# Will this change to a Trainium2 kernel pass its check?

The kernel runs 3 model parts in a row (pe, gru, lumina) on the 8 cores of one Trainium2 chip. It is written with Tile and Bass and kept as a source tree under src/, which a build step joins into one file. The check builds it, runs it in the instruction-level simulator with the race detector on, and compares the outputs with a reference. The source before the change passes.

## The change

~~~diff
--- a/src/gru/section.py
+++ b/src/gru/section.py
@@ -10,7 +10,7 @@
 BIASES = ((), (), (), (0, 1), (2, 3), (4,))
 def section(tc, a, t, k, ins, stream, tk):
     nc = tc.nc
-    s = Sems(tc, "g", own="ho yg yl yu lw fs dw fin", pe="pb pr pz pn pl pu dn fm bt yr", act="r z n da rl rp yc", dve="dv h t1 t2 zh on hb hm fy y st fi fo hr rs lf")
+    s = Sems(tc, "g", own="ho yg pl yu fs dw fin", pe="pb pr pz pn pu dn fm bt yr", act="r z n da rl rp yc", dve="dv h t1 t2 zh on hb hm fy y st fi fo hr rs lf lw yl")
     done = {}
     a.used.clear()
     with tc.tile_critical(name="gru", done=done):
@@ -71,11 +71,14 @@
         s.dn.up(mlp.spread_e(nc, a, t, stream, tk))
         s.dn.wait(nc.scalar, len(FREES) + 1)
         mlp.store_scale(nc, a, t, s)
+        s.fs.wait(nc.sync, 1)
+        for part in (1, 2):
+            tk["lw_o"] += l_load.w_o(nc, t, ins, stream, part)
         fold.second_half(nc, t, s, stream, tk, range(3, 6))
         s.bt.wait(nc.vector, 1)
         s.fs.up(fold.store(nc, a, t))
         mlp.finish_e(nc, a, t, s)
-        early = [(s.yg, ["y_g"]), (s.ho, ["hn_own"]), (s.yl, [0]), (s.yu, ["gyl", 1]), (s.lw, ["lwqkv"]), (s.fs, ["lbias", "lbv", "lwraw"]), (s.dw, ["w_down", "lw_oa"])]
+        early = [(s.yg, ["y_g"]), (s.ho, ["hn_own"]), (s.yu, ["gyl", 0, 1]), (s.fs, ["lwqkv", "lbias", "lbv", "lwraw"]), (s.dw, ["w_down"])]
         close(nc, a, s, done, "dve act pe pool", early)
 def loads(nc, t, s, ins, stream, tk):
     sp = nc.sync
--- a/src/lumina/load.py
+++ b/src/lumina/load.py
@@ -22,13 +22,14 @@
     k["lg"] += [stream.load(sp, t["lgp"][:, 64 * j : 64 * j + 64], ins[f"lumina_g_{x}n"][:].partition_broadcast(1)) for j, x in enumerate("qk")]
     k["lcs"] = [x for j, name in enumerate(("lumina_cos", "lumina_sin")) for x in rope.load(stream, sp, ins[name], t["lcs"], j, ((0, 2),))]
     return k
-def mlp_down(nc, t, ins, stream):
+def mlp_down(nc, t, ins, stream, half):
     w = ins["lumina_w_down"].rearrange("(r p m) n -> p r (m n)", r=8, m=4)
     out = t["lw_down"][:, :, :].rearrange("p (r m) n -> p r (m n)", r=8)
-    return {"lw_down": [stream.load(nc.sync, out[:, 4 * i : 4 * i + 4, :], w[:, 4 * i : 4 * i + 4, :]) for i in range(2)]}
+    four = slice(4 * half, 4 * half + 4)
+    return stream.load(nc.sync, out[:, four, :], w[:, four, :])
 def own_mod5(nc, t, every, pid):
     flat = every.rearrange("r o f -> (r o f)")[5 * c.D : 6 * c.D].unsqueeze(0)
-    nc.sync.dma_start(out=t["lm5row"][:, :], in_=flat[:, bass.ds(pid * 192, 192)])
+    nc.sync.dma_start(out=t["lm5row"][:, :], in_=flat[:, bass.ds(pid % 4 * 384, 384)])
 def gate_up(nc, t, ins, stream, i):
     name, m = ("gate", "up")[i % 2], i // 2
     w = ins["lumina_w_" + name].rearrange("(p c) n -> p c n", c=c.K)
@@ -36,8 +37,8 @@
 def w_o(nc, t, ins, stream, part):
     w = ins["lumina_w_o"].rearrange("(s d) n -> d s n", d=192)
     if part < 2:
-        return [stream.load(nc.sync, t["lw_oa"][:, i, :], w[0:128, i, :], max_dma_last_dim=SHORT) for i in range(4 * part, 4 * part + 4)]
-    return [stream.load((nc.sync, nc.gpsimd)[odd], t["lw_ob"][64 * odd : 64 * odd + 64, :, :], w[128:192, odd::2, :]) for odd in range(2)]
+        return [stream.load(nc.sync, t[f"lw_o{part}"][:, i, :], w[0:128, 4 * part + i, :], max_dma_last_dim=SHORT) for i in range(4)]
+    return [stream.load((nc.sync, nc.scalar)[odd], t["lw_ob"][64 * odd : 64 * odd + 64, :, :], w[128:192, odd::2, :]) for odd in range(2)]
 def rows(nc, t, every, stream):
     flat = every.rearrange("r o f -> (r o f)")[2 * c.D : 5 * c.D]
     return {"mod_rows": [stream.load(nc.sync, t["lmods"][:, 0:3, :], flat.rearrange("(j g f) -> g j f", j=3, g=4))]}
--- a/src/lumina/mlp.py
+++ b/src/lumina/mlp.py
@@ -3,15 +3,16 @@
 from src.lumina import config as c
 AF = mybir.ActivationFunctionType
 ALU = mybir.AluOpType
-PIECES = range(8)
+CHUNKS, STEPS = range(4), range(8)
+OUT, HALF = 384, 192
 def wires(tc):
     left = tc.alloc_semaphore("hid_left")
-    return [Wire(tc, f"hid{j}", left) for j in PIECES]
+    return [Wire(tc, f"hid{m}", left) for m in CHUNKS]
 def hidden(nc, a, t, s, stream, tk, k):
     if k == 0:
         for ticket in tk["lw_gu"]:
             stream.need(nc.tensor, ticket)
-    u, m = k // 4, k % 4
+    m, u = k // 2, k % 2
     s.sg.wait(nc.tensor, k - 1)
     s.hd.wait(nc.tensor, k - 1)
     for i, name in enumerate(("lw_gate", "lw_up")):
@@ -19,32 +20,34 @@
         for ch in range(c.K):
             last = nc.tensor.matmul(out, lhsT=t[name][:, ch, m::4], rhs=t["lh2_all"][:, :, ch, 16 * u : 16 * u + 16], start=ch == 0, stop=ch == c.K - 1)
         s.pg.up(last)
-def gate(t, k):
-    return t["lsg"][:, k % 4, 128 * (k // 4) : 128 * (k // 4) + 128]
 def silu(nc, a, t, s, k):
     s.pg.wait(nc.scalar, 2 * k + 1)
-    s.sg.up(nc.scalar.activation(gate(t, k), a.bank(2 * (k % 2), 128), AF.Silu))
+    s.sg.up(nc.scalar.activation(t["lsg"][:, k, :], a.bank(2 * (k % 2), 128), AF.Silu))
 def multiply(nc, a, t, s, k):
+    m, u = k // 2, k % 2
     s.sg.wait(nc.vector, k + 1)
     s.pg.wait(nc.vector, 2 * k + 2)
-    s.hd.up(nc.vector.tensor_tensor(out=t["lhid"][:, k, :], in0=a.bank(2 * (k % 2) + 1, 128), in1=gate(t, k), op=ALU.mult))
-def send(nc, t, s, wire, k):
-    s.hd.wait(nc.gpsimd, k + 1)
-    wire.put(nc, t["lhid_all"][:, k, :, :], t["lhid"][:, k, :], repeat="R p f -> S p R f")
-def down(nc, a, t, s, stream, tk, wire, k):
+    four = lambda x: x.unsqueeze(1).broadcast_to([128, 4, 128])
+    s.hd.up(nc.vector.tensor_tensor(out=t["lhid"][:, m, 4 * u : 4 * u + 4, :], in0=four(a.bank(2 * (k % 2) + 1, 128)), in1=four(t["lsg"][:, k, :]), op=ALU.mult))
+def send(nc, t, s, wire, m):
+    s.hd.wait(nc.gpsimd, 2 * m + 2)
+    wire.put(nc, t["lhid_all"][:, m, :, :], t["lhid"][:, m, :, :], rearrange="R p S f -> S p R f")
+def down(nc, a, t, s, stream, tk, wire, m):
     for ticket in tk["lw_down"]:
         stream.need(nc.tensor, ticket)
     wire.need(nc.tensor)
-    m = k % 4
-    for r in range(8):
-        last = nc.tensor.matmul(a.bank(4 + k // 4, 192), lhsT=t["lhid_all"][:, k, r, :], rhs=t["lw_down"][:, 4 * r + m, :], start=m + r == 0, stop=m + r == 10)
-    if m == 3:
-        s.pd.up(last)
-def finish(nc, a, t, s, u, x):
+    parts = ((0, OUT),) if m < 3 else ((0, HALF), (HALF, HALF))
+    for at, w in parts:
+        for r in range(8):
+            last = nc.tensor.matmul(a.bank(4, w, at=at), lhsT=t["lhid_all"][:, m, r, :], rhs=t["lw_down"][:, 4 * r + m, at : at + w], start=m + r == 0, stop=m + r == 10, skip_group_check=True)
+        if m == 3:
+            s.pd.up(last)
+def finish(nc, a, t, s, x):
     v = nc.vector
-    s.pd.wait(v, s.pd.count())
-    if u == 0:
-        x.need(v)
-    s.yt.wait(v, s.yt.up(v.tensor_tensor(out=t["lyt"][:, :], in0=a.bank(4 + u, 192), in1=t["lm5"][:, :], op=ALU.mult)))
-    s.y.up(v.tensor_tensor(out=t[f"ly{u}"][:, :], in0=t["lx_all"][:, u, :], in1=t["lyt"][:, :], op=ALU.add))
+    x.need(v)
+    for h in range(2):
+        cols = slice(HALF * h, HALF * h + HALF)
+        s.pd.wait(v, h + 1)
+        s.yt.wait(v, s.yt.up(v.tensor_tensor(out=t["lyt"][:, cols], in0=a.bank(4, HALF, at=HALF * h), in1=t["lm5"][:, cols], op=ALU.mult)))
+        s.y.up(v.tensor_tensor(out=t["ly"][:, cols], in0=t["lx_all"][:, cols], in1=t["lyt"][:, cols], op=ALU.add))
 
--- a/src/lumina/mod.py
+++ b/src/lumina/mod.py
@@ -54,7 +54,7 @@
     s.mr.up(nc.scalar.copy(t[f"mod{2 + i}"][:, :], a.bank(5 + i, c.W)))
 def spread_own(nc, a, t, s):
     s.m1.wait(nc.tensor, 1)
-    s.mp.up(nc.tensor.matmul(a.bank(6, 192), lhsT=t["lone"][:, :], rhs=t["lm5row"][:, :], start=True, stop=True))
+    s.mp.up(nc.tensor.matmul(a.bank(6, c.W), lhsT=t["lone"][:, :], rhs=t["lm5row"][:, :], start=True, stop=True))
     s.mp.wait(nc.scalar, s.mp.count())
-    s.mr.up(nc.scalar.copy(t["lm5"][:, :], a.bank(6, 192)))
+    s.mr.up(nc.scalar.copy(t["lm5"][:, :], a.bank(6, c.W)))
 
--- a/src/lumina/out.py
+++ b/src/lumina/out.py
@@ -1,11 +1,11 @@
 from src.common.first import to_first
-from src.lumina import config as c
-HALF, COLS = c.D // 2, c.D // 8
-def send(tc, t, u, body):
-    out = t[f"lout{u}"]
-    to_first(tc, [(lambda rank: out[:, COLS * rank : COLS * rank + COLS], t[f"ly{u}"][:, :])], [out[:, :]], f"y2_{u}", body)
-def store(nc, t, out, u, here):
+from src.lumina.mlp import OUT
+def send(tc, t, body):
+    outs = t["lout0"], t["lout1"]
+    place = lambda rank: outs[rank // 4][:, OUT * (rank % 4) : OUT * (rank % 4) + OUT]
+    to_first(tc, [(place, t["ly"][:, :])], [x[:, :] for x in outs], "y2", body)
+def store(nc, t, out, here):
     rows = out.rearrange("(n p) d -> p n d", n=2)
-    nc.sync.dma_start(out=rows[:, u, 0:HALF], in_=t[f"lout{u}"][:, 0:HALF], cond=here[0])
-    nc.scalar.dma_start(out=rows[:, u, HALF:], in_=t[f"lout{u}"][:, HALF:], cond=here[1])
+    for u, queue in enumerate((nc.sync, nc.scalar)):
+        queue.dma_start(out=rows[:, u, :], in_=t[f"lout{u}"][:, :], cond=here[u])
 
--- a/src/lumina/plan.py
+++ b/src/lumina/plan.py
@@ -26,16 +26,21 @@
     "lwqkv": ("D", 31744, (128, 6, 576), BF),
 }
 PLAN = {
-    "lw_oa": ("A", 0, (128, 8, 1536), BF),
-    "lw_ob": ("A", 24576, (128, 4, 1536), BF),
+    "lw_o0": ("A", 0, (128, 4, 1536), BF),
+    "lw_o1": ("B", 27648, (128, 4, 1536), BF),
+    "lw_ob": ("B", 39936, (128, 4, 1536), BF),
     "lw_gate": ("B", 0, (128, 12, 512), BF),
     "lw_up": ("B", 12288, (128, 12, 512), BF),
-    "lw_down": ("A", 36864, (128, 32, 192), BF),
-    "lxs": ("A", 49152, (32, 8, 192), F32),
-    "lout1": ("A", 55296, (128, 1536), BF),
+    "lw_down": ("A", 36864, (128, 32, 384), BF),
+    "lout1": ("A", 61440, (128, 1536), BF),
     "lmods": ("C", 0, (4, 4, 384), F32),
     "lgroup": ("C", 6144, (4, 128), F32),
     "lone": ("C", 6656, (1, 128), F32),
+    "lm5row": ("C", 7168, (1, 384), F32),
+    "lrb": ("C", 8704, (128, 4, 32), BF),
+    "lperm": ("C", 8960, (128, 128), F32),
+    "lxs": ("C", 9472, (128, 384), F32),
+    "lyt": ("C", 11008, (128, 384), F32),
     "mod2": ("D", 4096, (128, 384), F32),
     "mod3": ("D", 5632, (128, 384), F32),
     "mod4": ("D", 7168, (128, 384), F32),
@@ -59,21 +64,17 @@
     "lnmT": ("A", 54432, (128, 256), BF),
     "lrc": ("A", 54944, (128, 3, 256), F32),
     "lsend": ("A", 58016, (128, 8, 2, 32), BF),
-    "lrecv": ("B", 43008, (128, 8, 2, 32), BF),
-    "lrb": ("A", 60064, (128, 4, 32), BF),
-    "lmodh": ("B", 27648, (128, 384), F32),
-    "lh2": ("B", 29184, (128, 384), BF),
-    "lh2_own": ("B", 29952, (128, 12, 32), BF),
-    "lh2_all": ("B", 30720, (128, 8, 12, 32), BF),
-    "lsg": ("B", 36864, (128, 4, 256), F32),
-    "lhid": ("B", 40960, (128, 8, 128), BF),
-    "lhid_all": ("B", 44032, (128, 8, 8, 128), BF),
+    "lrecv": ("B", 52224, (128, 8, 2, 32), BF),
+    "lh2_all": ("A", 12288, (128, 8, 12, 32), BF),
+    "lsg": ("A", 18432, (128, 8, 128), F32),
+    "lhid": ("A", 22528, (128, 4, 8, 128), BF),
+    "lmodh": ("A", 30720, (128, 384), F32),
+    "lh2": ("A", 32256, (128, 384), BF),
+    "lh2_own": ("A", 33024, (128, 12, 32), BF),
+    "lhid_all": ("B", 44032, (128, 4, 8, 128), BF),
     "lout0": ("B", 60416, (128, 1536), BF),
-    "ly0": ("B", 63488, (128, 192), BF),
-    "ly1": ("B", 63872, (128, 192), BF),
-    "lyt": ("B", 64256, (128, 192), F32),
-    "lx_all": ("B", 24576, (128, 2, 192), F32),
-    "lm5": ("B", 26112, (128, 192), F32),
-    "lm5row": ("B", 26880, (1, 192), F32),
+    "ly": ("B", 63488, (128, 384), BF),
+    "lx_all": ("B", 24576, (128, 384), F32),
+    "lm5": ("B", 26112, (128, 384), F32),
 }
 
--- a/src/lumina/proj.py
+++ b/src/lumina/proj.py
@@ -12,7 +12,7 @@
         if i == 8:
             s.rb.wait(nc.tensor, 1)
         left = t["lrecv"][:, i, 0, :] if i < 8 else t["lrb"][:, i - 8, :]
-        w = t["lw_oa"][:, i, :] if i < 8 else t["lw_ob"][:, i - 8, :]
+        w = t[("lw_o0", "lw_o1", "lw_ob")[i // 4]][:, i % 4, :]
         for g in range(4):
             last = nc.tensor.matmul(a.bank(0, c.W, rows=slice(32 * g, 32 * g + 32)), lhsT=left, rhs=w[:, c.W * g : c.W * g + c.W], start=i == 0, stop=i == 11, skip_group_check=True)
     s.pj.up(last)
@@ -24,9 +24,13 @@
     s.xt.wait(v, 1)
     s.xm.up(v.tensor_tensor(out=t["lxm"][:, :], in0=t["gyl"][:, :], in1=t["lt32"][:, :], op=ALU.add))
     s.xm.wait(v, 1)
-def unfold(nc, t, s):
-    s.xm.wait(nc.scalar, 1)
-    s.rp.wait(nc.scalar, 1)
-    for g in range(4):
-        s.xs.up(nc.scalar.copy(t["lxs"][:, 2 * g : 2 * g + 2, :].rearrange("p s f -> p (s f)"), t["lxm"][32 * g : 32 * g + 32, :]))
+def permutation(nc, t, k, s):
+    cut = lambda x, pattern: x.rearrange(pattern, g=4, t=2)
+    s.pr.up(nc.vector.tensor_copy(cut(t["lperm"][:, :], "p (t g i) -> p t g i"), cut(k.ident32[:, :], "p (g t i) -> p t g i")))
+def deal(nc, a, t, s):
+    s.pr.wait(nc.tensor, 1)
+    s.xm.wait(nc.tensor, 1)
+    s.px.up(nc.tensor.matmul(a.bank(7, c.W), lhsT=t["lperm"][:, :], rhs=t["lxm"][:, :], start=True, stop=True))
+    s.px.wait(nc.scalar, 1)
+    s.xs.up(nc.scalar.copy(t["lxs"][:, :], a.bank(7, c.W)))
 
--- a/src/lumina/sections.py
+++ b/src/lumina/sections.py
@@ -9,8 +9,6 @@
     a.used.clear()
     with tc.tile_critical(name="lumina_attention", done=done):
         tk |= load.rows(nc, t, every, stream)
-        for part in (1, 2):
-            tk["lw_o"] += load.w_o(nc, t, ins, stream, part)
         rows.need(nc.tensor)
         for j in range(3):
             qkv.project(nc, a, t, s, j)
@@ -60,15 +58,16 @@
         close(nc, a, s, done, "act pe", [(s.yp, ["gyp"])])
 def project(tc, a, t, k, ins, stream, tk, heads):
     nc = tc.nc
-    s = Sems(tc, "lo", own="ho xs fin", pe="pj fm mp", act="rl rp mr", dve="rb m4 xt xm st fi fo hs hr m1")
+    s = Sems(tc, "lo", own="ho xs fin", pe="pj fm mp px", act="rl rp mr", dve="rb m4 xt xm st fi fo hs hr m1 pr")
     done = {}
     a.used.clear()
     with tc.tile_critical(name="lumina_projection", done=done):
         heads.need(nc.vector, nc.tensor)
         heads.need(nc.sync)
-        tk |= load.mlp_down(nc, t, ins, stream)
+        tk["lw_down"] = [load.mlp_down(nc, t, ins, stream, 0)]
         proj.pair_up(nc, t, s)
         s.m1.up(nc.vector.memset(t["lone"][:, :], 1.0))
+        proj.permutation(nc, t, k, s)
         proj.project(nc, a, t, s, stream, tk)
         proj.add(nc, a, t, s, stream, tk)
         ln.stats(nc, t, s, t["lxm"][:, :])
@@ -77,36 +76,26 @@
         ln.rstd(nc, t, k, s)
         ln.normalize_second(nc, t, s)
         ln.turn(nc, s, t["lh2_own"][:, :, :], t["lh2"][:, :])
-        proj.unfold(nc, t, s)
+        proj.deal(nc, a, t, s)
         mod.spread_own(nc, a, t, s)
-        warm(nc, a, t, 8)
+        warm(nc, a, t, 8, 5)
         close(nc, a, s, done, "dve pe act", [(s.ho, ["lh2_own"]), (s.xs, ["lxs"])])
-def first_tile(tc, a, t, k, stream, tk, rows, pieces, x):
+def last(tc, a, t, k, ins, stream, tk, rows, chunks, x):
     nc = tc.nc
     s = Sems(tc, "lm", own="hd y fin", pe="pg pd", act="sg", dve="yt")
     done = {}
     a.used.clear()
-    with tc.tile_critical(name="lumina_mlp_0", done=done):
-        rows.need(nc.tensor)
-        for i in range(8):
+    with tc.tile_critical(name="lumina_mlp", done=done):
+        rows.need(nc.tensor, nc.sync)
+        tk["lw_down"].append(load.mlp_down(nc, t, ins, stream, 1))
+        for i in mlp.STEPS:
             mlp.hidden(nc, a, t, s, stream, tk, i)
             mlp.silu(nc, a, t, s, i)
             mlp.multiply(nc, a, t, s, i)
-        for j in mlp.PIECES:
-            mlp.send(nc, t, s, pieces[j], j)
-        for j in range(4):
-            mlp.down(nc, a, t, s, stream, tk, pieces[j], j)
-        mlp.finish(nc, a, t, s, 0, x)
-        done[(pieces[0].left, sum(wire.n for wire in pieces))] = []
-        close(nc, a, s, done, "dve act pe", [(s.y, ["ly0"])])
-def second_tile(tc, a, t, k, stream, tk, pieces, x):
-    nc = tc.nc
-    s = Sems(tc, "ln", own="y fin", pe="pd", dve="yt")
-    done = {}
-    a.used.clear()
-    with tc.tile_critical(name="lumina_mlp_1", done=done):
-        for j in range(4, 8):
-            mlp.down(nc, a, t, s, stream, tk, pieces[j], j)
-        mlp.finish(nc, a, t, s, 1, x)
-        close(nc, a, s, done, "dve pe", [(s.y, ["ly1"])])
+        for m in mlp.CHUNKS:
+            mlp.send(nc, t, s, chunks[m], m)
+            mlp.down(nc, a, t, s, stream, tk, chunks[m], m)
+        mlp.finish(nc, a, t, s, x)
+        done[(chunks[0].left, sum(wire.n for wire in chunks))] = []
+        close(nc, a, s, done, "dve act pe", [(s.y, ["ly"])])
 
--- a/src/main.py
+++ b/src/main.py
@@ -1,9 +1,9 @@
 from src.schedule import run
 MESH = ("core_a", "core_b", "hbm")
 def input_shard_spec():
-    cols = {n: (None, MESH) for n in ("pe_w_q", "pe_w_k", "pe_w_v", "lumina_w_mod", "lumina_w_q", "lumina_w_k", "lumina_w_v", "lumina_w_gate", "lumina_w_up", "lumina_w_down")}
+    cols = {n: (None, MESH) for n in ("pe_w_q", "pe_w_k", "pe_w_v", "lumina_w_mod", "lumina_w_q", "lumina_w_k", "lumina_w_v", "lumina_w_gate", "lumina_w_up")}
     vecs = {n: (MESH,) for n in ("pe_b_q", "pe_b_k", "pe_b_v", "lumina_b_mod")}
-    return cols | vecs | {"gru_h0": (MESH, None)}
+    return cols | vecs | {"gru_h0": (MESH, None), "lumina_w_down": (None, MESH[1:])}
 def tile_stack_pe_gru_lumina_kernel(tc, ins, outs):
     run(tc, ins, outs)
 
--- a/src/schedule.py
+++ b/src/schedule.py
@@ -32,7 +32,7 @@
     tc.no_sync_barrier()
     stream = Stream(tc)
     rows, heads, rows2, x = (exchange.Wire(tc, n) for n in ("rows", "heads", "rows2", "x"))
-    pieces = mlp.wires(tc)
+    chunks = mlp.wires(tc)
     def before_mix():
         tk = front.section(tc, a, t, k, ins, stream)
         tc.no_sync_barrier()
@@ -70,14 +70,12 @@
     to_first(tc, gru_out.sends(t, y1), [y1[:, :]], "y1")
     tc.no_sync_barrier()
     sections.project(tc, a, t, k, ins, stream, tk, heads)
-    nc.sync.dma_start(out=outs[1][:, :], in_=y1[:, :], cond=pid == 0, max_dma_last_dim=2048)
     tc.no_sync_barrier()
     rows2.send(tc, (t["lh2_all"][:, :, :, :], t["lh2_own"][:, :, :]), repeat="R p q i -> S p R q i")
-    x.send(tc, *((t["lx_all"][:, u, :], t["lxs"][16 * u : 16 * u + 16, :, :]) for u in range(2)), rearrange="R j S f -> S (R j) f")
+    x.send(tc, (t["lx_all"][:, :], t["lxs"][:, :]), rearrange="R (S i) f -> S (R i) f")
     tc.no_sync_barrier()
-    l_out.send(tc, t, 0, lambda: sections.first_tile(tc, a, t, k, stream, tk, rows2, pieces, x))
+    l_out.send(tc, t, lambda: sections.last(tc, a, t, k, ins, stream, tk, rows2, chunks, x))
     tc.no_sync_barrier()
-    l_out.send(tc, t, 1, lambda: sections.second_tile(tc, a, t, k, stream, tk, pieces, x))
-    for u in range(2):
-        l_out.store(nc, t, outs[2], u, (pid == 0, pid_act == 0))
+    nc.sync.dma_start(out=outs[1][:, :], in_=y1[:, :], cond=pid == 0, max_dma_last_dim=2048)
+    l_out.store(nc, t, outs[2], (pid == 0, pid_act == 0))
 
~~~

## Review

The diff moves or adds many tiles in src/lumina/plan.py, for example lw_o1 and lw_ob into region B, lh2_all, lsg and lhid into region A, and lperm and lxs into region C. From that hunk: which lumina tiles lie in each region before the change, at which offsets, and does the file declare who may share bytes?

~~~text
$ cat -n src/lumina/plan.py | sed -n '1,80p'
1	from src.common.arena import BF, F32, I32
2	EARLY = {
3	    "w_mod": ("A", 0, (128, 12, 1152), BF),
4	    "modv": ("D", 14336, (65, 384), F32),
5	    "bmod": ("D", 64512, (65, 384), BF),
6	    "lvrow": ("D", 18688, (12, 128), BF),
7	    "condb": ("D", 18944, (128, 12), BF),
8	    "lwraw": ("C", 0, (128, 3, 12, 192), BF),
9	    "lgrow": ("C", 13824, (3, 128), BF),
10	    "lcs": ("C", 14080, (128, 2, 2, 32), BF),
11	    "lcsdup": ("C", 14336, (128, 2, 2, 128), BF),
12	    "modrow": ("D", 42112, (4, 768), F32),
13	    "cosL": ("C", 15872, (128, 256), BF),
14	    "sinL": ("D", 18944, (128, 256), BF),
15	    "scaleT": ("D", 15392, (128, 12), F32),
16	    "modb": ("D", 15680, (128, 12), BF),
17	    "lbias": ("D", 3904, (128, 16), F32),
18	    "lgv": ("D", 3968, (128, 4), F32),
19	    "lraw": ("D", 4000, (128, 12), F32),
20	    "lmv": ("D", 4064, (128, 4), F32),
21	    "lbv": ("D", 64512, (1, 192), BF),
22	    "lgp": ("D", 64256, (1, 128), BF),
23	    "lgs": ("D", 3008, (1, 4), BF),
24	    "lsb": ("D", 2944, (128, 4), F32),
25	    "lflag": ("D", 2976, (1, 1), I32),
26	    "lwqkv": ("D", 31744, (128, 6, 576), BF),
27	}
28	PLAN = {
29	    "lw_oa": ("A", 0, (128, 8, 1536), BF),
30	    "lw_ob": ("A", 24576, (128, 4, 1536), BF),
31	    "lw_gate": ("B", 0, (128, 12, 512), BF),
32	    "lw_up": ("B", 12288, (128, 12, 512), BF),
33	    "lw_down": ("A", 36864, (128, 32, 192), BF),
34	    "lxs": ("A", 49152, (32, 8, 192), F32),
35	    "lout1": ("A", 55296, (128, 1536), BF),
36	    "lmods": ("C", 0, (4, 4, 384), F32),
37	    "lgroup": ("C", 6144, (4, 128), F32),
38	    "lone": ("C", 6656, (1, 128), F32),
39	    "mod2": ("D", 4096, (128, 384), F32),
40	    "mod3": ("D", 5632, (128, 384), F32),
41	    "mod4": ("D", 7168, (128, 384), F32),
42	    "lt32": ("D", 10240, (128, 384), F32),
43	    "lxm": ("D", 11776, (128, 384), F32),
44	    "lh1": ("D", 15872, (128, 192), BF),
45	    "hn_own": ("D", 27520, (128, 6, 32), BF),
46	    "hn_all": ("D", 22528, (128, 8, 6, 32), BF),
47	    "hn2": ("A", 37248, (128, 6, 256), BF),
48	    "lqg": ("A", 40320, (128, 3, 256), BF),
49	    "lsq": ("A", 41856, (128, 3, 256), BF),
50	    "lq0": ("A", 43392, (128, 3, 256), BF),
51	    "lrs": ("A", 44928, (128, 3, 256), BF),
52	    "ltmp": ("A", 46464, (128, 3, 256), BF),
53	    "lrope": ("A", 48000, (128, 3, 256), BF),
54	    "lk2": ("A", 49536, (64, 256), BF),
55	    "lV": ("A", 50048, (128, 2, 320), BF),
56	    "lP": ("A", 51328, (128, 3, 2, 256), BF),
57	    "lln": ("A", 60416, (128, 768), F32),
58	    "lnmx": ("A", 54400, (128, 4), BF),
59	    "lnmT": ("A", 54432, (128, 256), BF),
60	    "lrc": ("A", 54944, (128, 3, 256), F32),
61	    "lsend": ("A", 58016, (128, 8, 2, 32), BF),
62	    "lrecv": ("B", 43008, (128, 8, 2, 32), BF),
63	    "lrb": ("A", 60064, (128, 4, 32), BF),
64	    "lmodh": ("B", 27648, (128, 384), F32),
65	    "lh2": ("B", 29184, (128, 384), BF),
66	    "lh2_own": ("B", 29952, (128, 12, 32), BF),
67	    "lh2_all": ("B", 30720, (128, 8, 12, 32), BF),
68	    "lsg": ("B", 36864, (128, 4, 256), F32),
69	    "lhid": ("B", 40960, (128, 8, 128), BF),
70	    "lhid_all": ("B", 44032, (128, 8, 8, 128), BF),
71	    "lout0": ("B", 60416, (128, 1536), BF),
72	    "ly0": ("B", 63488, (128, 192), BF),
73	    "ly1": ("B", 63872, (128, 192), BF),
74	    "lyt": ("B", 64256, (128, 192), F32),
75	    "lx_all": ("B", 24576, (128, 2, 192), F32),
76	    "lm5": ("B", 26112, (128, 192), F32),
77	    "lm5row": ("B", 26880, (1, 192), F32),
78	}
~~~

The plan file gives a region, byte offset and shape per tile; it does not say who else lies there. From its numbers the new lw_o1 and lw_ob take B 27648 to 52224, and lrecv takes B 52224 to 53248. Hazards: earlier B tiles under the w_o loads; remote writes to lrecv, lh2_all and lhid_all; lm5row and lrb over lwraw in C; lw_down over lsend and lln. From the src/gru/section.py hunk: where do fs, lw and yl stand?

~~~text
$ cat -n src/gru/section.py | sed -n '1,80p'
1	from src.common.sems import Sems, close
2	from src.gru import config as c
3	from src.gru import drive, load, out, recur
4	from src.lumina import fold, ln
5	from src.lumina import load as l_load
6	from src.pe import mlp
7	FREES = (5,)
8	FIRST_HALVES = ((), (), (0,), (1, 2), (3, 4), (5,))
9	SECOND_HALVES = ((), (), (), (0,), (1,), (2,))
10	BIASES = ((), (), (), (0, 1), (2, 3), (4,))
11	def section(tc, a, t, k, ins, stream, tk):
12	    nc = tc.nc
13	    s = Sems(tc, "g", own="ho yg yl yu lw fs dw fin", pe="pb pr pz pn pl pu dn fm bt yr", act="r z n da rl rp yc", dve="dv h t1 t2 zh on hb hm fy y st fi fo hr rs lf")
14	    done = {}
15	    a.used.clear()
16	    with tc.tile_critical(name="gru", done=done):
17	        e = iter(range(mlp.M))
18	        for b in range(6):
19	            drive.all_rows(nc, a, t, s, stream, tk, b)
20	        for step in range(c.STEPS):
21	            for gate in (0, 2, 1):
22	                if step == 0:
23	                    drive.share(nc, a, t, s, stream, tk, 0, gate)
24	                recur.state_share(nc, a, t, s, stream, tk, step, gate)
25	            if step + 1 < c.STEPS:
26	                drive.share(nc, a, t, s, stream, tk, step + 1, 0)
27	                down_e(nc, a, t, s, e, 1)
28	                for gate in (2, 1):
29	                    drive.share(nc, a, t, s, stream, tk, step + 1, gate)
30	            if step == 0:
31	                mlp.turn_back(nc, a, t, k, s)
32	            else:
33	                down_e(nc, a, t, s, e, 2)
34	            bias = fold.biases(nc, a, t, stream, tk, BIASES[step])
35	        s.bt.up(bias)
36	        out.last(nc, a, t, s, stream, tk)
37	        nc.scalar.preload_act_table_set("sigmoid_and_others")
38	        for b in (1, 3, 5):
39	            drive.store_all(nc, a, t, s, b)
40	        for step in range(c.STEPS):
41	            recur.gates(nc, a, t, s, step)
42	            if step == 0:
43	                mlp.store_rows(nc, a, t, s, 0)
44	            fold.first_half(nc, t, s, stream, tk, FIRST_HALVES[step])
45	        nc.scalar.preload_act_table_set("natural_log_exp_and_others")
46	        drive.first_state(nc, t, s, stream, tk)
47	        for b in (0, 2, 4):
48	            drive.store_all(nc, a, t, s, b)
49	        for step in range(c.STEPS):
50	            recur.products(nc, a, t, s, step)
51	            recur.next_state(nc, t, s, step)
52	            if step == 0:
53	                mlp.store_rows(nc, a, t, s, 1)
54	                loads(nc, t, s, ins, stream, tk)
55	            if step == 4:
56	                out.residual(nc, t, s, stream, tk)
57	            fold.second_half(nc, t, s, stream, tk, SECOND_HALVES[step])
58	        out.add_last(nc, a, t, s)
59	        s.yl.wait(nc.vector, 1)
60	        ln.stats(nc, t, s, t["gy4"][:, :])
61	        down_e(nc, a, t, s, e, 3)
62	        ln.mix(nc, a, t, k, s, 2)
63	        down_e(nc, a, t, s, e, 6)
64	        ln.unmix(nc, a, t, s, 2)
65	        ln.rstd(nc, t, k, s)
66	        ln.normalize(nc, t, s, t["lh1"][:, :], t["gy4"][:, :])
67	        ln.turn(nc, s, t["hn_own"][:, :, :], t["lh1"][:, :])
68	        out.unfold(nc, a, t, s)
69	        out.store_unfolded(nc, a, t, s)
70	        s.dw.up(down_e(nc, a, t, s, e, mlp.M))
71	        s.dn.up(mlp.spread_e(nc, a, t, stream, tk))
72	        s.dn.wait(nc.scalar, len(FREES) + 1)
73	        mlp.store_scale(nc, a, t, s)
74	        fold.second_half(nc, t, s, stream, tk, range(3, 6))
75	        s.bt.wait(nc.vector, 1)
76	        s.fs.up(fold.store(nc, a, t))
77	        mlp.finish_e(nc, a, t, s)
78	        early = [(s.yg, ["y_g"]), (s.ho, ["hn_own"]), (s.yl, [0]), (s.yu, ["gyl", 1]), (s.lw, ["lwqkv"]), (s.fs, ["lbias", "lbv", "lwraw"]), (s.dw, ["w_down", "lw_oa"])]
79	        close(nc, a, s, done, "dve act pe pool", early)
80	def loads(nc, t, s, ins, stream, tk):
~~~

In src/gru/section.py the hunk puts the two w_o loads after mlp.store_scale at line 73 and before fold.second_half at line 74, with fs raised at line 76 by fold.store. The early list at line 78 changes its names too. The diff uses a.bank and tiles of t, and plan line 1 imports its data types from src.common.arena: how does that file place tiles and how does it treat names?

~~~text
$ cat -n src/common/arena.py | sed -n '1,80p'
1	from concourse import mybir
2	BF = mybir.dt.bfloat16
3	F32 = mybir.dt.float32
4	I32 = mybir.dt.int32
5	SIZE = {BF: 2, F32: 4, I32: 4}
6	REGIONS = {"A": (0, 65536), "B": (65536, 65536), "C": (131072, 16384), "D": (147456, 65344)}
7	TOTAL = 212800
8	BANK = 512
9	class Tensors(dict):
10	    def __init__(self, used):
11	        super().__init__()
12	        self.used = used
13	    def __getitem__(self, name):
14	        self.used.add(name)
15	        return super().__getitem__(name)
16	class Arena:
17	    def __init__(self, nc):
18	        self.nc = nc
19	        base = -(-nc.sbuf_base // 32) * 32
20	        self.slab = nc.alloc_sbuf_tensor("arena_slab", [128, TOTAL], mybir.dt.uint8)
21	        self.base = base
22	        self.pairs = [nc.alloc_psum_tensor(f"banks{2 * i}{2 * i + 1}", [128, 2 * BANK], F32) for i in range(4)]
23	        self.used = set()
24	        self.t = Tensors(self.used)
25	    def place(self, plan):
26	        for name, (region, offset, shape, dtype) in plan.items():
27	            start, room = REGIONS[region]
28	            size = SIZE[dtype]
29	            for n in shape[1:]:
30	                size *= n
31	            assert offset % 32 == 0 and offset + size <= room, (name, offset, size, room)
32	            assert name not in self.t, name
33	            self.t[name] = self.nc.alloc_sbuf_tensor_at(name, list(shape), dtype, offset=self.base + start + offset)
34	        return self.t
35	    def bank(self, i, cols=BANK, rows=slice(0, 128), at=0):
36	        start = BANK * (i % 2) + at
37	        assert start + cols <= 2 * BANK
38	        self.used.add(i // 2)
39	        return self.pairs[i // 2][rows, start : start + cols]
40	    def bank_bf(self, i, cols=2 * BANK, rows=slice(0, 128), at=0):
41	        return self.bank(i, cols // 2, rows, at // 2).bitcast(BF)
42	    def whole(self, *names):
43	        out = []
44	        for n in names:
45	            x = self.pairs[n] if isinstance(n, int) else dict.__getitem__(self.t, n)
46	            out.append(x[tuple(slice(None) for _ in x.shape)])
47	        return out
48	    def touched(self, *but):
49	        names = [n for n in self.used if n not in but]
50	        return self.whole(*sorted(names, key=str))
~~~

src/common/arena.py lines 25 to 34 place each tile at region start plus offset with no check on overlap, and line 36 to 39 give a bank of 512 columns and record the pair only in used. Nothing in these lines orders accesses to shared bytes. Following the placement call of the new plan offsets: which tiles not starting with l lie in regions A, B and C, at which offsets?

~~~text
$ grep -rnE '"[^l"][A-Za-z0-9_]*": \("[ABC]"' src
src/pe/plan.py:3:    "x": ("A", 0, (128, 10, 1024), BF),
src/pe/plan.py:4:    "hT": ("A", 20480, (128, 8, 1280), BF),
src/pe/plan.py:5:    "wraw": ("A", 40960, (128, 3, 8, 128), BF),
src/pe/plan.py:6:    "wqkv": ("A", 47104, (128, 3, 8, 128), BF),
src/pe/plan.py:7:    "hrow0": ("A", 53248, (128, 1024), BF),
src/pe/plan.py:8:    "hrow1": ("A", 55296, (128, 1024), BF),
src/pe/plan.py:10:    "qk0": ("A", 57344, (128, 2, 1280), BF),
src/pe/plan.py:11:    "csrow": ("A", 62464, (128, 2, 10, 32), BF),
src/pe/plan.py:12:    "w_down": ("A", 0, (128, 32, 1024), BF),
src/pe/plan.py:13:    "w_up0": ("B", 0, (128, 8, 2048), BF),
src/pe/plan.py:14:    "w_up1": ("B", 32768, (128, 8, 2048), BF),
src/pe/plan.py:15:    "w_o": ("C", 0, (128, 8, 1024), BF),
src/gru/plan.py:3:    "w_in": ("B", 0, (128, 6, 2304), BF),
src/gru/plan.py:4:    "w_back": ("B", 27648, (128, 6, 2304), BF),
src/gru/plan.py:5:    "gw_o": ("B", 55296, (128, 6, 768), BF),
src/lumina/plan.py:3:    "w_mod": ("A", 0, (128, 12, 1152), BF),
src/lumina/plan.py:13:    "cosL": ("C", 15872, (128, 256), BF),
src/lumina/plan.py:47:    "hn2": ("A", 37248, (128, 6, 256), BF),
~~~

The list shows w_back at B 27648 with 6 times 2304 times 2, that is 27648 bytes, so up to 55296, under lw_o1, lw_ob and lrecv; w_down and w_in in A and B too. The diff also moves pl to own and lw and yl to the dve list. Following those names: which engines raise and wait s.fs, s.lw, s.yl, s.pl, s.dn, s.bt and s.lf, and who names lw_oa, w_back or own_mod5?

~~~text
$ grep -rnE 's\.(fs|lw|yl|pl|dn|bt|lf|yu)\.|w_back"|own_mod5|lw_oa|lw_ob' src
src/pe/mlp.py:30:    s.dn.up(last)
src/pe/mlp.py:35:    s.dn.wait(nc.vector, i + 1)
src/gru/recur.py:14:                stream.need(pe, tk["w_back"][q // 2])
src/gru/recur.py:18:            last = pe.matmul(out, lhsT=state[:, q, :], rhs=t["w_back"][:, q, at + c.W * g : at + c.W * g + c.W],
src/gru/section.py:35:        s.bt.up(bias)
src/gru/section.py:59:        s.yl.wait(nc.vector, 1)
src/gru/section.py:71:        s.dn.up(mlp.spread_e(nc, a, t, stream, tk))
src/gru/section.py:72:        s.dn.wait(nc.scalar, len(FREES) + 1)
src/gru/section.py:75:        s.bt.wait(nc.vector, 1)
src/gru/section.py:76:        s.fs.up(fold.store(nc, a, t))
src/gru/section.py:78:        early = [(s.yg, ["y_g"]), (s.ho, ["hn_own"]), (s.yl, [0]), (s.yu, ["gyl", 1]), (s.lw, ["lwqkv"]), (s.fs, ["lbias", "lbv", "lwraw"]), (s.dw, ["w_down", "lw_oa"])]
src/gru/section.py:89:    s.dn.wait(sp, 1)
src/gru/section.py:97:            s.dn.up(last)
src/gru/plan.py:4:    "w_back": ("B", 27648, (128, 6, 2304), BF),
src/gru/load.py:9:    return {"w_back": chunked(ins["gru_w_back"], t["w_back"], stream, nc.sync, 3)}
src/gru/out.py:31:    s.pl.up(last)
src/gru/out.py:33:    s.yl.wait(nc.tensor, 1)
src/gru/out.py:43:    s.yu.up(nc.scalar.copy(t["gyl"][:, :], a.bank(3, 2 * c.W)))
src/gru/out.py:50:    s.pl.wait(nc.vector, 1)
src/gru/out.py:52:    s.yl.up(nc.vector.tensor_tensor(out=t["gy4"][:, :], in0=a.bank(0, c.W), in1=t["gx4"][:, :], op=ALU.add))
src/schedule.py:63:    l_load.own_mod5(nc, t, every, pid)
src/lumina/proj.py:15:        w = t["lw_oa"][:, i, :] if i < 8 else t["lw_ob"][:, i - 8, :]
src/lumina/plan.py:29:    "lw_oa": ("A", 0, (128, 8, 1536), BF),
src/lumina/plan.py:30:    "lw_ob": ("A", 24576, (128, 4, 1536), BF),
src/lumina/fold.py:34:        s.lf.up(nc.scalar.activation(folded(t, q), t["lwraw"][:, :, q, :], AF.Copy, scale=t["scaleT"][:, q : q + 1]))
src/lumina/fold.py:40:        s.lf.wait(v, q + 1)
src/lumina/fold.py:41:        s.lw.up(v.scalar_tensor_tensor(folded(t, q), t["lwraw"][:, :, c.K1 + q, :], t["scaleT"][:, c.K1 + q : c.K1 + q + 1], folded(t, q), ALU.mult, ALU.add))
src/lumina/load.py:29:def own_mod5(nc, t, every, pid):
src/lumina/load.py:39:        return [stream.load(nc.sync, t["lw_oa"][:, i, :], w[0:128, i, :], max_dma_last_dim=SHORT) for i in range(4 * part, 4 * part + 4)]
src/lumina/load.py:40:    return [stream.load((nc.sync, nc.gpsimd)[odd], t["lw_ob"][64 * odd : 64 * odd + 64, :, :], w[128:192, odd::2, :]) for odd in range(2)]
~~~

The grep shows s.lf raised by nc.scalar at fold.py line 34, s.lw and s.yl raised on the vector engine, s.pl raised in src/gru/out.py line 31, and w_back read by the PE at recur.py line 18 only among the printed matmuls. own_mod5 runs at src/schedule.py line 63. Following Sems, imported at section.py line 1: does a list name mean one shared count, which engine clears it, and what do early and close do?

~~~text
$ cat -n src/common/sems.py | sed -n '1,80p'
1	ENGINES = {"pe": "tensor", "act": "scalar", "dve": "vector", "pool": "gpsimd"}
2	class Sem:
3	    def __init__(self, tc, name):
4	        self.sem = tc.alloc_semaphore(name)
5	        self.n = self.base = 0
6	        self.seen = {}
7	    def rebase(self):
8	        self.base = self.n
9	        return self
10	    def count(self):
11	        return self.n - self.base
12	    def up(self, inst, by=1):
13	        inst.then_inc(self.sem, by)
14	        self.n += by
15	        return self.count()
16	    def wait(self, engine, value):
17	        key = str(engine.engine)
18	        value += self.base
19	        if value > self.base and value > self.seen.get(key, 0):
20	            engine.wait_ge(self.sem, value)
21	            self.seen[key] = value
22	class Sems:
23	    banks = {}
24	    @classmethod
25	    def start(cls):
26	        cls.banks.clear()
27	    def __init__(self, tc, section, own="", **by_engine):
28	        for name in own.split():
29	            setattr(self, name, Sem(tc, f"{section}_{name}"))
30	        for engine, names in by_engine.items():
31	            bank = self.banks.setdefault(engine, [])
32	            for i, name in enumerate(names.split()):
33	                if i == len(bank):
34	                    bank.append(Sem(tc, f"{engine}_{i}"))
35	                assert not hasattr(self, name), name
36	                setattr(self, name, bank[i].rebase())
37	def close(nc, a, s, done, engines, early=(), dram=(), most=None, late=()):
38	    named = [n for _, names in early for n in names]
39	    for sem, names in early:
40	        done[(sem.sem, sem.n)] = a.whole(*names)
41	    if most:
42	        done[(most.sem, most.n)] = a.touched(*named, *late)
43	    for e in engines.split():
44	        s.fin.up(getattr(nc, ENGINES[e]).drain(fusable=True))
45	    done[(s.fin.sem, s.fin.n)] = (a.whole(*late) if most else a.touched(*named)) + list(dram)
~~~

src/common/sems.py shows that names given by engine are positions in a pool shared by all sections, with a running base and no clear, at lines 30 to 36; early pairs take the whole count at line 40, and yl and lw leave that list as they join the pool. Dropping pl shifts later pe positions, and lw and yl extend dve. Following the call of Sems: which sections use those positions?

~~~text
$ grep -rnE 'Sems\(tc|y_g|\.whole\(|\bwarm\(|lw_o"\]|lw_down"\]|"lln"|"lsend"|no_sync_barrier|close\(' src
src/pe/mlp.py:47:    out, ps = t["y_g"][:, 512 * half : 512 * half + 512], a.bank_bf(ROW_BANKS[half], 512, rows=slice(0, 96))
src/pe/front.py:22:    s = Sems(tc, "pf", own="ws fg fin", pe="gt bm tr ct pj rt nr pv st2 po fl qt", act="be ht cs qb vv ex ln qs",
src/pe/front.py:36:                warm(nc, a, t, i, 7)
src/pe/front.py:118:        close(nc, a, s, done, "dve act pe pool", [(s.fg, ["flag", "send"])])
src/pe/plan.py:65:    "y_g": ("D", 28672, (96, 1024), BF),
src/pe/attention.py:84:    warm(nc, a, t, 7)
src/pe/attention.py:88:    warm(nc, a, t, 6)
src/pe/mlp_section.py:10:    s = Sems(tc, "pm", own="ge yt fin", pe="mt gt lt lp up dn", pool="ld", dve="mc lc se gm xm lq ls lb lf2")
src/pe/mlp_section.py:48:        close(nc, a, s, done, "dve act pe pool", [(s.ge, ["hid", 2]), (s.yt, ["gxT", 0, 1])], [every])
src/pe/back.py:8:    s = Sems(tc, "pb", own="h2 mv fin", pe="vt mb pj fm tr xr sd ls", act="la vec xc", dve="pp wo st ag fi fo hr", pool="ve rs")
src/pe/back.py:25:        warm(nc, a, t, 4, 0)
src/pe/back.py:52:        close(nc, a, s, done, "dve act pe pool", [(s.mv, ["modv", 3])], most=s.h2)
src/pe/out.py:7:    return [(lambda rank: rows[rank], t["y_g"][:, :])]
src/gru/section.py:13:    s = Sems(tc, "g", own="ho yg yl yu lw fs dw fin", pe="pb pr pz pn pl pu dn fm bt yr", act="r z n da rl rp yc", dve="dv h t1 t2 zh on hb hm fy y st fi fo hr rs lf")
src/gru/section.py:78:        early = [(s.yg, ["y_g"]), (s.ho, ["hn_own"]), (s.yl, [0]), (s.yu, ["gyl", 1]), (s.lw, ["lwqkv"]), (s.fs, ["lbias", "lbv", "lwraw"]), (s.dw, ["w_down", "lw_oa"])]
src/gru/section.py:79:        close(nc, a, s, done, "dve act pe pool", early)
src/gru/section.py:82:    tk["lw_o"] = []
src/gru/section.py:90:    tk["lw_o"] += l_load.w_o(nc, t, ins, stream, 0)
src/gru/load.py:22:    return [stream.load(nc.sync, t["gx4"][32 * g : 32 * g + 32, :], t["y_g"][64:96, c.W * g : c.W * g + c.W]) for g in range(c.FOLD)]
src/gru/out.py:13:        pe.matmul(half(a, n), lhsT=k.ident[0:64, 0:64], rhs=t["y_g"][0:64, at : at + w], start=True, stop=False, skip_group_check=True)
src/schedule.py:32:    tc.no_sync_barrier()
src/schedule.py:38:        tc.no_sync_barrier()
src/schedule.py:41:        tc.no_sync_barrier()
src/schedule.py:48:    tc.no_sync_barrier()
src/schedule.py:51:    tc.no_sync_barrier()
src/schedule.py:53:    tc.no_sync_barrier()
src/schedule.py:56:    tc.no_sync_barrier()
src/schedule.py:58:    tc.no_sync_barrier()
src/schedule.py:60:    tc.no_sync_barrier()
src/schedule.py:65:    tc.no_sync_barrier()
src/schedule.py:66:    heads.send(tc, (t["lrecv"][:, :, :, :], t["lsend"][:, :, :, :]), rearrange="R p S n i -> S p R n i")
src/schedule.py:67:    tc.no_sync_barrier()
src/schedule.py:69:    tc.no_sync_barrier()
src/schedule.py:71:    tc.no_sync_barrier()
src/schedule.py:74:    tc.no_sync_barrier()
src/schedule.py:77:    tc.no_sync_barrier()
src/schedule.py:79:    tc.no_sync_barrier()
src/common/warm.py:1:def warm(nc, a, t, n, bank=7, times=4):
src/common/arena.py:50:        return self.whole(*sorted(names, key=str))
src/common/sems.py:37:def close(nc, a, s, done, engines, early=(), dram=(), most=None, late=()):
(65 lines in all)
~~~

The list, cut at 40 of 65 lines, prints the Sems lines of pf, pm, pb and g, which all draw on the pools, and the printed lines raise dve names only from vector except lf, which stays at its own position. Exchange and stream are still open. In the mlp hunk, finish reads columns 0 to 191 of bank 4 at pd 1 while the PE may still write columns 192 to 383 of it, for arena.py BANK is 512 F32 columns. Do library lines treat one PSUM bank as a unit for reads, writes or races?

~~~text
$ grep -rnE '(psum|PSUM).*[bB]ank|[bB]ank.*(psum|PSUM|race|collision|same|concurrent)|zero_region|2KB|2 KiB' lib/concourse
(library or docs, not printed)
~~~

The grep shows that library lines do treat a PSUM bank as a unit: lib/concourse/race_detector.pyi line 45 describes two engines that access one bank within one 32-partition quadrant, and the einsum kernel at lines 599 to 600 says that a matmul with start=True clears flags, not data, of a whole bank. Following that pointer: is such an access by the PE and the vector engine reported even when the columns differ, and with which conditions or exceptions?

~~~text
$ cat -n lib/concourse/race_detector.pyi | sed -n '20,90p'
(library or docs, not printed)
~~~

One case of the stub's rule (lines 45 to 46) is that two engines use the same bank in the same 32-partition quadrant and no order holds between the two accesses; a read counts as an access, and the bytes need not overlap; finish reading bank 4 after pd 1 while the PE writes its second half fits it. An earlier stop would come first, so from the diff's src/schedule.py hunks: where do own_mod5 over lwraw and heads.send stand?

~~~text
$ cat -n src/schedule.py | sed -n '26,84p'
26	    a.place(GRU_PLAN)
27	    a.place(LUMINA_PLAN)
28	    nc.vector.memset(t["ones"][:, :], 1.0)
29	    nc.vector.memset(t["V"][:, :, 64:128], 1.0)
30	    k.early(nc)
31	    k.sums(nc)
32	    tc.no_sync_barrier()
33	    stream = Stream(tc)
34	    rows, heads, rows2, x = (exchange.Wire(tc, n) for n in ("rows", "heads", "rows2", "x"))
35	    pieces = mlp.wires(tc)
36	    def before_mix():
37	        tk = front.section(tc, a, t, k, ins, stream)
38	        tc.no_sync_barrier()
39	        load.own_rows(nc, t, ins)
40	        pid = nc.sync.partition_id()
41	        tc.no_sync_barrier()
42	        attention_true_max.again(tc, a, t, k)
43	        return tk, (pid, nc.scalar.partition_id(), nc.gpsimd.partition_id())
44	    tk, (pid, pid_act, pid_pool) = exchange.scatter(tc, [(t["recv"][:, :, :], t["send"][:, :, :])], body=before_mix)
45	    back.section(tc, a, t, k, ins, stream, tk)
46	    every = mod.gather(tc, t)
47	    mlp_section.section(tc, a, t, k, ins, stream, tk, every)
48	    tc.no_sync_barrier()
49	    (y0_g, y0_e), y1 = pe_out.buffers(nc), gru_out.buffer(nc)
50	    flag = l_true_max.load_flag(nc, t)
51	    tc.no_sync_barrier()
52	    gru_section.section(tc, a, t, k, ins, stream, tk)
53	    tc.no_sync_barrier()
54	    to_first(tc, pe_out.send_g(t, y0_g), [y0_g[:, :]], "y0_g")
55	    pe_out.store(nc.gpsimd, y0_g, outs[0], pid_pool == 0)
56	    tc.no_sync_barrier()
57	    rows.send(tc, (t["hn_all"][:, :, :, :], t["hn_own"][:, :, :]), repeat="R p q i -> S p R q i")
58	    tc.no_sync_barrier()
59	    to_first(tc, pe_out.send_e(t, y0_e), [y0_e[:, :]], "y0_e")
60	    tc.no_sync_barrier()
61	    sections.attend(tc, a, t, k, ins, stream, tk, every, rows)
62	    pe_out.store(nc.sync, y0_e, outs[0], pid == 0)
63	    l_load.own_mod5(nc, t, every, pid)
64	    l_true_max.again(tc, a, t, k, flag)
65	    tc.no_sync_barrier()
66	    heads.send(tc, (t["lrecv"][:, :, :, :], t["lsend"][:, :, :, :]), rearrange="R p S n i -> S p R n i")
67	    tc.no_sync_barrier()
68	    sections.early_rows(tc, a, t, k, stream, tk)
69	    tc.no_sync_barrier()
70	    to_first(tc, gru_out.sends(t, y1), [y1[:, :]], "y1")
71	    tc.no_sync_barrier()
72	    sections.project(tc, a, t, k, ins, stream, tk, heads)
73	    nc.sync.dma_start(out=outs[1][:, :], in_=y1[:, :], cond=pid == 0, max_dma_last_dim=2048)
74	    tc.no_sync_barrier()
75	    rows2.send(tc, (t["lh2_all"][:, :, :, :], t["lh2_own"][:, :, :]), repeat="R p q i -> S p R q i")
76	    x.send(tc, *((t["lx_all"][:, u, :], t["lxs"][16 * u : 16 * u + 16, :, :]) for u in range(2)), rearrange="R j S f -> S (R j) f")
77	    tc.no_sync_barrier()
78	    l_out.send(tc, t, 0, lambda: sections.first_tile(tc, a, t, k, stream, tk, rows2, pieces, x))
79	    tc.no_sync_barrier()
80	    l_out.send(tc, t, 1, lambda: sections.second_tile(tc, a, t, k, stream, tk, pieces, x))
81	    for u in range(2):
82	        l_out.store(nc, t, outs[2], u, (pid == 0, pid_act == 0))
~~~

src/schedule.py puts own_mod5 at line 63, after gru (line 52) and attend (line 61), whereas lwraw is named as released at fs; heads.send precedes project. The sync wait on fs could still stop the kernel before the MLP. The fs grep pointed to fold.py lines 34 to 41 and to fold.store: do second_half and store run without anything that the sync queue issues after its wait?

~~~text
$ cat -n src/lumina/fold.py | sed -n '8,62p'
8	        stream.need(nc.tensor, ticket)
9	    s.gt.up(nc.tensor.transpose(a.bank_bf(0, 4, at=160)[:, 0:3], t["lgrow"][:, :], k.ident[0:3, 0:3]))
10	def weight(t, ch, at, m):
11	    return t["lwraw"][:, at // 192, ch, at % 192 : at % 192 + m]
12	def biases(nc, a, t, stream, tk, parts):
13	    for ticket in tk["lqkv"] if parts else ():
14	        stream.need(nc.tensor, ticket)
15	    last = None
16	    for col, at, m, p in (BIASES[i] for i in parts if i < len(BIASES)):
17	        for ch in range(c.K):
18	            last = nc.tensor.matmul(a.bank(4, 1, rows=slice(p, p + m), at=100 + col), lhsT=weight(t, ch, at, m), rhs=t["modb"][:, ch : ch + 1], start=ch == 0, stop=ch == c.K - 1, skip_group_check=True)
19	    for ch in range(c.K if len(BIASES) in parts else 0):
20	        last = nc.tensor.matmul(a.bank(4, 192, rows=slice(0, 1), at=256), lhsT=t["modb"][:, ch : ch + 1], rhs=weight(t, ch, 384, 192), start=ch == 0, stop=ch == c.K - 1, skip_group_check=True)
21	    return last
22	def store_gains(nc, a, t, s):
23	    s.gt.wait(nc.vector, 1)
24	    nc.vector.tensor_copy(t["lgv"][:, 0:3], a.bank_bf(0, 4, at=160)[:, 0:3])
25	def store(nc, a, t):
26	    nc.vector.tensor_copy(t["lbias"][:, 0:3], a.bank(4, 3, at=100))
27	    return nc.vector.tensor_copy(t["lbv"][:, :], a.bank(4, 192, rows=slice(0, 1), at=256))
28	def folded(t, q):
29	    return t["lwqkv"][:, q, :].rearrange("p (m n) -> p m n", m=3)
30	def first_half(nc, t, s, stream, tk, chunks):
31	    for q in chunks:
32	        for ticket in tk["lqkv"]:
33	            stream.need(nc.scalar, ticket)
34	        s.lf.up(nc.scalar.activation(folded(t, q), t["lwraw"][:, :, q, :], AF.Copy, scale=t["scaleT"][:, q : q + 1]))
35	def second_half(nc, t, s, stream, tk, chunks):
36	    v = nc.vector
37	    for q in chunks:
38	        for ticket in tk["lqkv"]:
39	            stream.need(v, ticket)
40	        s.lf.wait(v, q + 1)
41	        s.lw.up(v.scalar_tensor_tensor(folded(t, q), t["lwraw"][:, :, c.K1 + q, :], t["scaleT"][:, c.K1 + q : c.K1 + q + 1], folded(t, q), ALU.mult, ALU.add))
~~~

fold.py answers that fs is raised by a vector copy (lines 25 to 27) after waits on lqkv tickets and lf, and line 76's store after bt; no printed line there needs a later sync instruction. The diff still calls stream.load on nc.scalar, stream.need, wire.put with rearrange and need with two engines. Which printed lines in src/common show the signatures and the waits of load, need and put?

~~~text
$ grep -rnE 'def (load|need|put|send|warm|__init__)|class (Stream|Wire)|then_inc|wait_ge|ticket|rearrange|repeat|lane|remote|for (e|engine|x) in' src/common
src/common/first.py:17:                cc.remote_dma(place(rank), source, remote_sem=cc.sems[0], pid=first.pnc, routing_id=first.rid, dma_engine_mask=mask)
src/common/warm.py:1:def warm(nc, a, t, n, bank=7, times=4):
src/common/warm.py:4:        nc.tensor.matmul(a.bank(bank, 128 * times).rearrange("p (n c) -> p n c", n=times), lhsT=t["ones"][:, :], rhs=ones, start=True, stop=True)
src/common/arena.py:10:    def __init__(self, used):
src/common/arena.py:17:    def __init__(self, nc):
src/common/stream.py:2:class Stream:
src/common/stream.py:3:    def __init__(self, tc):
src/common/stream.py:7:    def load(self, queue, out, in_, **how):
src/common/stream.py:16:            queue.wait_ge(sem, 16 * turn)
src/common/stream.py:17:        queue.dma_start(out=out, in_=in_, **how).then_inc(sem, 16)
src/common/stream.py:20:    def need(self, engine, ticket):
src/common/stream.py:21:        sem, value = ticket
src/common/stream.py:24:            engine.wait_ge(sem, value)
src/common/consts.py:15:    def __init__(self, tc, arena):
src/common/consts.py:42:            v.tensor_reduce(out=mix[:, 0:w], in_=i32[:, :].rearrange("p (j m) -> p m j", j=n), axis=AX.X, op=ALU.add)
src/common/rope.py:1:def load(stream, queue, source, csrow, j, blocks):
src/common/rope.py:2:    tickets, tile = [], 0
src/common/rope.py:4:        src = source[at : at + 128 * w, :].rearrange("(p n) d -> p n d", n=w)
src/common/rope.py:5:        tickets.append(stream.load(queue, csrow[:, j, tile : tile + w, :], src))
src/common/rope.py:7:    return tickets
src/common/rope.py:10:    dst = out[:, j, tiles, 64 * h : 64 * h + 64].rearrange("p n (i two) -> p n i two", two=2)
src/common/turns.py:6:    def __init__(self, **programs):
src/common/exchange.py:8:            n = cc.remote_dma_broadcast_einops(recv, send, remote_sem=sem, rearrange=pattern)
src/common/exchange.py:14:        n = cc.remote_dma_broadcast_einops(recv, send, remote_sem=cc.sems[0], repeat=pattern)
src/common/exchange.py:16:class Wire:
src/common/exchange.py:17:    def __init__(self, tc, name, left=None):
src/common/exchange.py:20:    def put(self, nc, recv, send, **pattern):
src/common/exchange.py:21:        nc.gpsimd.remote_dma_broadcast_einops(recv, send, remote_sem=self.came, local_sem=self.left, **pattern)
src/common/exchange.py:23:    def send(self, tc, *pairs, **pattern):
src/common/exchange.py:28:            done[(self.left, self.n)] = list({x.tensor.name: x.tensor.ap() for pair in pairs for x in pair}.values())
src/common/exchange.py:29:    def need(self, *engines):
src/common/exchange.py:30:        for engine in engines:
src/common/exchange.py:31:            engine.wait_ge(self.came, self.n)
src/common/sems.py:3:    def __init__(self, tc, name):
src/common/sems.py:13:        inst.then_inc(self.sem, by)
src/common/sems.py:20:            engine.wait_ge(self.sem, value)
src/common/sems.py:27:    def __init__(self, tc, section, own="", **by_engine):
src/common/sems.py:43:    for e in engines.split():
~~~

The grep shows that put takes rearrange or repeat through keywords (exchange.py lines 20 and 21), that need loops over several engines (29 to 31), and that load may wait for an earlier turn (stream.py line 16), whose conditions were not shown. These lines show no refusal. The question for the check: does the unordered vector read of bank 4 during later matmuls into it end the run as a race?

## Verdict

1. Before, down and finish used bank 4 for the first token tile and bank 5 for the second. Now bank 4 holds all 384 columns; arena.py lines 8 and 35 to 39 give a bank 512 F32 columns, so both halves share it.
2. For m equal to 3 the PE raises pd after columns 0 to 191, then issues eight matmuls into columns 192 to 383. finish waits for pd 1 and reads the first half. No wait in the diff orders that vector read against those eight matmuls. race_detector.pyi lines 44 to 49 name this a bank conflict even without byte overlap. It should fire.
3. w_back (B 27648 to 55296) lies under lw_o1, lw_ob and lrecv. fs follows bt, a PE mark after the recurrence (section.py lines 20 to 35, 75, 76); the scalar load follows dn at line 72. These close the w_o loads. heads follows attend (schedule.py lines 61 to 66), so lrecv is likely safe.
4. fs needs no later sync instruction in fold.py lines 25 to 41; stream.py line 16 can wait for an earlier turn, weighed as a small open deadlock risk.
5. own_mod5 follows gru (schedule.py lines 52, 63), so lwraw is likely done. lw_down over lsend and lln, and lhid_all over lw_ob, rest on rows2 arrival; likely safe, not fully read.
6. lw and yl are raised on the vector engine; pool positions elsewhere were not all read, weighed as small.
Step 2 weighs most.

Forecast: data race.

## The check

~~~text
tile_stack_pe_gru_lumina.py: 49 modules, 2275 lines
E   concourse.bass_interp.WorkerRaceCondition: Worker process crashed during simulation: 1 (exit code 1), 2 (exit code 1), 4 (exit code 1), 5 (exit code 1), 6 (exit code 1), 7 (exit code 1), 8 (exit code 1)
E   Worker 1 raised bass_rust.PsumBankConflict: PSUM bank conflict (core 0): DVE READ(banks45) and the earlier PE WRITE(banks45) both use PSUM bank 4, partitions 0-31, and nothing orders them: the earlier instruction is PE instruction #2253 and engine DVE is only synchronized with PE instructions through #2249. Two engines may not access one 2048-byte PSUM bank within the same 32-partition quadrant at the same time, reads included and whether or not their bytes overlap (here partitions 0-127 on PE and 0-127 on DVE): the bank is one single-ported RAM per partition and the hardware does not arbitrate. On trn2 the NEFF runs to completion and NRT reports TRAINIUM_NC_ERROR_TYPE_PSUM_COLLISION (NRT_EXEC_COMPLETED_WITH_ERR, code 1004), a colliding read can return corrupted data and a colliding Activation or DVE write is mostly dropped; measured for every pairing of a PE write, an Activation read or write and a DVE read or write in one block, clean across quadrants and across banks. Order the two with a semaphore wait, or put them on different banks. (neuron-cc's scheduler fences such pairs,
E   Prior Instruction I-5511 :  PE Matmult out=[dt.float32@banks45_set+192:[[1024, 128], [1, 192]]] in=[dt.bfloat16@timed_kernel/lw_down_224_set+5952:[[12288, 128], [1, 192]], dt.bfloat16@timed_kernel/lhid_all_264_set+3456:[[4096, 128], [1, 128]]] start_tensor_calc=False stop_tensor_calc=False tile_size=(128, 128) tile_position=(0, 0)  layer=timed_kernel
E   Current Instruction I-5518 : DVE TensorTensor wait:S[PE_88]>=410 out=[dt.float32@timed_kernel/lyt_233_set:[[384, 128], [1, 192]]] in=[dt.float32@banks45_set:[[1024, 128], [1, 192]], dt.float32@timed_kernel/lm5_268_set:[[384, 128], [1, 192]]] op=AluOpType.mult  update:S[dve_0]++1 layer=timed_kernel
E   Prior WRITE AP: PhysicalAccessPattern(ap=[[1024, 128], [1, 192]], offset=192, dtype=dt.float32, dynamic_ap_info=None, memref='banks45', memsetref='banks45_set', shape_register=None, bass_ap=None)
E   Current READ AP: PhysicalAccessPattern(ap=[[1024, 128], [1, 192]], offset=0, dtype=dt.float32, dynamic_ap_info=None, memref='banks45', memsetref='banks45_set', shape_register=None, bass_ap=None)
E   Prior Instruction Traceback:
E     File "test_sim_stack_pe_gru_lumina.py", line 1161, in test_tile_stack_pe_gru_lumina
E       _rtest()
E     File "test_sim_stack_pe_gru_lumina.py", line 867, in test_tile_stack_pe_gru_lumina
E       _ret = tile_stack_pe_gru_lumina_kernel(tc, ins, outs)
E     File "src/main.py:8, in tile_stack_pe_gru_lumina_kernel
E       schedule__run(tc, ins, outs)
E     File "src/schedule.py:77, in schedule__run
E       lumina_out__send(tc, t, lambda: lumina_sections__last(tc, a, t, k, ins, stream, tk, rows2, chunks, x))
E     File "src/lumina/out.py:6, in lumina_out__send
E       common_first__to_first(tc, [(place, t["ly"][:, :])], [x[:, :] for x in outs], "y2", body)
E     File "src/common/first.py:13, in common_first__to_first
E       body()
E     File "src/schedule.py:77, in <lambda>
E       lumina_out__send(tc, t, lambda: lumina_sections__last(tc, a, t, k, ins, stream, tk, rows2, chunks, x))
E     File "src/lumina/sections.py:97, in lumina_sections__last
E       lumina_mlp__down(nc, a, t, s, stream, tk, chunks[m], m)
E     File "src/lumina/mlp.py:42, in lumina_mlp__down
E       last = nc.tensor.matmul(a.bank(4, w, at=at), lhsT=t["lhid_all"][:, m, r, :], rhs=t["lw_down"][:, 4 * r + m, at : at + w], start=m + r == 0, stop=m + r == 10, skip_group_check=True)
E   Current Instruction Traceback:
E     File "test_sim_stack_pe_gru_lumina.py", line 1161, in test_tile_stack_pe_gru_lumina
E       _rtest()
E     File "test_sim_stack_pe_gru_lumina.py", line 867, in test_tile_stack_pe_gru_lumina
E       _ret = tile_stack_pe_gru_lumina_kernel(tc, ins, outs)
E     File "src/main.py:8, in tile_stack_pe_gru_lumina_kernel
E       schedule__run(tc, ins, outs)
E     File "src/schedule.py:77, in schedule__run
E       lumina_out__send(tc, t, lambda: lumina_sections__last(tc, a, t, k, ins, stream, tk, rows2, chunks, x))
E     File "src/lumina/out.py:6, in lumina_out__send
E       common_first__to_first(tc, [(place, t["ly"][:, :])], [x[:, :] for x in outs], "y2", body)
E     File "src/common/first.py:13, in common_first__to_first
E       body()
E     File "src/schedule.py:77, in <lambda>
E       lumina_out__send(tc, t, lambda: lumina_sections__last(tc, a, t, k, ins, stream, tk, rows2, chunks, x))
...
E       lumina_mlp__finish(nc, a, t, s, x)
E     File "src/lumina/mlp.py:51, in lumina_mlp__finish
E       s.yt.wait(v, s.yt.up(v.tensor_tensor(out=t["lyt"][:, cols], in0=a.bank(4, lumina_mlp__HALF, at=lumina_mlp__HALF * h), in1=t["lm5"][:, cols], op=lumina_mlp__ALU.mult)))
E   (The other workers' errors are in this exception's `raised`, and on stderr.)
1 failed
~~~

## Finding the cause

The check answers that the unordered read ends the run: the vector TensorTensor of src/lumina/mlp.py line 51 meets a matmul of line 42 at offset 192 of banks45. Only the error of worker 1 is printed; the others are said to be on stderr. Following check.log: does it show the errors of the other crashed workers?

~~~text
$ grep -rnE 'Worker [0-9]+ raised|PSUM bank [0-9]|SemaphoreRace|conflicting with|uninitialized|RaceCondition:' check.log
478:E   concourse.bass_interp.WorkerRaceCondition: Worker process crashed during simulation: 1 (exit code 1), 2 (exit code 1), 4 (exit code 1), 5 (exit code 1), 6 (exit code 1), 7 (exit code 1), 8 (exit code 1)
479:E   Worker 1 raised bass_rust.PsumBankConflict: PSUM bank conflict (core 0): DVE READ(banks45) and the earlier PE WRITE(banks45) both use PSUM bank 4, partitions 0-31, and nothing orders them: the earlier instruction is PE instruction #2253 and engine DVE is only synchronized with PE instructions through #2249. Two
~~~

The cure would give the second half a bank of its own, and the traceback names bank 4 through a.bank in src/lumina/mlp.py. Which lines under src/lumina use a bank, and is bank 5 written or read by the lines of the MLP section?

~~~text
$ grep -rnE 'a\.bank|warm\(' src/lumina
src/lumina/proj.py:17:            last = nc.tensor.matmul(a.bank(0, c.W, rows=slice(32 * g, 32 * g + 32)), lhsT=left, rhs=w[:, c.W * g : c.W * g + c.W], start=i == 0, stop=i == 11, skip_group_check=True)
src/lumina/proj.py:23:    s.xt.up(v.tensor_tensor(out=t["lt32"][:, :], in0=a.bank(0, c.W), in1=t["mod2"][:, :], op=ALU.mult))
src/lumina/proj.py:33:    s.px.up(nc.tensor.matmul(a.bank(7, c.W), lhsT=t["lperm"][:, :], rhs=t["lxm"][:, :], start=True, stop=True))
src/lumina/proj.py:35:    s.xs.up(nc.scalar.copy(t["lxs"][:, :], a.bank(7, c.W)))
src/lumina/sections.py:57:        warm(nc, a, t, 6, 5)
src/lumina/sections.py:81:        warm(nc, a, t, 8, 5)
src/lumina/tables.py:13:            last = rope.transpose(nc, t["lcsdup"], j, n, 2, n, k.ident, a.bank(2, 256, at=256 * j))
src/lumina/tables.py:19:        last = nc.vector.tensor_copy(dst, a.bank(2, 256, at=256 * j).rearrange("p (m s i) -> p s m i", m=2, s=8))
src/lumina/mlp.py:19:        out = a.bank(2 * (k % 2) + i, 128).rearrange("p (s i) -> p s i", s=8)
src/lumina/mlp.py:25:    s.sg.up(nc.scalar.activation(t["lsg"][:, k, :], a.bank(2 * (k % 2), 128), AF.Silu))
src/lumina/mlp.py:31:    s.hd.up(nc.vector.tensor_tensor(out=t["lhid"][:, m, 4 * u : 4 * u + 4, :], in0=four(a.bank(2 * (k % 2) + 1, 128)), in1=four(t["lsg"][:, k, :]), op=ALU.mult))
src/lumina/mlp.py:42:            last = nc.tensor.matmul(a.bank(4, w, at=at), lhsT=t["lhid_all"][:, m, r, :], rhs=t["lw_down"][:, 4 * r + m, at : at + w], start=m + r == 0, stop=m + r == 10, skip_group_check=True)
src/lumina/mlp.py:51:        s.yt.wait(v, s.yt.up(v.tensor_tensor(out=t["lyt"][:, cols], in0=a.bank(4, HALF, at=HALF * h), in1=t["lm5"][:, cols], op=ALU.mult)))
src/lumina/bound.py:18:    s.lp.up(nc.tensor.matmul(a.bank(0, 1, at=120), lhsT=t["ones"][0:1, :], rhs=t["lgs"][:, 2:3], start=True, stop=True))
src/lumina/bound.py:22:    s.lb.wait(v, s.lb.up(v.tensor_copy(sb[:, 2:3], a.bank(0, 1, at=120))))
src/lumina/attention_true_max.py:15:        ps = a.bank(0, 256)
src/lumina/attention_true_max.py:19:        row = a.bank_bf(1, 128, rows=slice(0, 1))
src/lumina/attention_true_max.py:23:        ps = a.bank(2, 256)
src/lumina/attention_true_max.py:30:        nc.tensor.matmul(a.bank(bank, 256, at=at), lhsT=t["lV"][:, u, v : v + 128], rhs=t["lP"][:, h, u, :], start=u == 0, stop=u == 1)
src/lumina/attention_true_max.py:32:    nc.vector.reciprocal(rc, a.bank(bank, 256, rows=sums, at=at))
src/lumina/attention_true_max.py:34:    attend.weigh(nc, t["lsend"][out, :, slot, :], cut(a.bank(bank, 256, rows=out, at=at)), cut(rc))
src/lumina/mod.py:9:    s.qt.up(nc.tensor.transpose(a.bank_bf(6, 12), t["lvrow"][:, :], k.ident[0:12, 0:12]))
src/lumina/mod.py:12:    s.qs.up(nc.scalar.activation(t["condb"][:, :], a.bank_bf(6, 12), AF.Silu))
src/lumina/mod.py:17:            last = nc.tensor.matmul(a.bank(7, c.W, rows=slice(32 * n, 32 * n + 1)), lhsT=t["condb"][:, ch : ch + 1], rhs=t["w_mod"][:, ch, c.W * n : c.W * n + c.W], start=ch == 0, stop=False)
src/lumina/mod.py:22:        last = nc.tensor.matmul(a.bank(7, c.W, rows=row), lhsT=t["ones"][row, 0:1], rhs=t["bmod"][row, :], start=False, stop=True)
src/lumina/mod.py:28:        s.mv.up(nc.scalar.copy(t["modv"][row, :], a.bank(7, c.W, rows=row)))
src/lumina/mod.py:40:        last = nc.tensor.transpose(a.bank(0, 4, at=4 * q), chunks[:, q, :], k.ident32[0:4, 0:4])
src/lumina/mod.py:44:    ps = a.bank(0, 4 * c.K1).rearrange("p (q n h) -> p n h q", q=c.K1, n=2)
src/lumina/mod.py:51:    s.mp.up(nc.tensor.matmul(a.bank(5 + i, c.W), lhsT=t["lgroup"][:, :], rhs=t["lmods"][:, i, :], start=True, stop=True))
src/lumina/mod.py:54:    s.mr.up(nc.scalar.copy(t[f"mod{2 + i}"][:, :], a.bank(5 + i, c.W)))
src/lumina/mod.py:57:    s.mp.up(nc.tensor.matmul(a.bank(6, c.W), lhsT=t["lone"][:, :], rhs=t["lm5row"][:, :], start=True, stop=True))
src/lumina/mod.py:59:    s.mr.up(nc.scalar.copy(t["lm5"][:, :], a.bank(6, c.W)))
src/lumina/fold.py:9:    s.gt.up(nc.tensor.transpose(a.bank_bf(0, 4, at=160)[:, 0:3], t["lgrow"][:, :], k.ident[0:3, 0:3]))
src/lumina/fold.py:18:            last = nc.tensor.matmul(a.bank(4, 1, rows=slice(p, p + m), at=100 + col), lhsT=weight(t, ch, at, m), rhs=t["modb"][:, ch : ch + 1], start=ch == 0, stop=ch == c.K - 1, skip_group_check=True)
src/lumina/fold.py:20:        last = nc.tensor.matmul(a.bank(4, 192, rows=slice(0, 1), at=256), lhsT=t["modb"][:, ch : ch + 1], rhs=weight(t, ch, 384, 192), start=ch == 0, stop=ch == c.K - 1, skip_group_check=True)
src/lumina/fold.py:24:    nc.vector.tensor_copy(t["lgv"][:, 0:3], a.bank_bf(0, 4, at=160)[:, 0:3])
src/lumina/fold.py:26:    nc.vector.tensor_copy(t["lbias"][:, 0:3], a.bank(4, 3, at=100))
src/lumina/fold.py:27:    return nc.vector.tensor_copy(t["lbv"][:, :], a.bank(4, 192, rows=slice(0, 1), at=256))
src/lumina/ln.py:15:    s.fm.up(norm.fold_mix(nc, a.bank(bank, 2), k.mix4, t["lmv"][:, 0:2]))
src/lumina/ln.py:18:    s.fo.up(nc.vector.tensor_copy(t["lmv"][:, 0:2], a.bank(bank, 2)))
(53 lines in all)
~~~

The grep of check.log shows one worker error, that of worker 1 on bank 4; what the other six crashed workers raised stays open. Among the src/lumina/mlp.py lines, hidden takes banks 0 to 3 and down and finish take bank 4; no printed line of that file takes bank 5. This patch gives the second half bank 5: does the race go, and do the outputs match?

The message names a DVE read and an earlier PE write in PSUM bank 4 with nothing ordering them. In src/lumina/mlp.py, down raises pd after the first 192 columns of the last chunk, then issues eight more matmuls into columns 192 to 383 (line 42). finish waits for pd 1 and multiplies columns 0 to 191 (line 51). DVE is synchronized through PE instruction 2249 while 2253, at offset 192, is later. The change set this off by putting both halves at a.bank(4, ..., at=...), because a bank holds 512 F32 columns; before, finish and the following matmuls used banks 4 and 5. With one bank per half, the first half can be read while the PE fills the second, so the overlap that the change sets up stays.

~~~diff
--- a/src/lumina/mlp.py
+++ b/src/lumina/mlp.py
@@ -36,10 +36,10 @@
     for ticket in tk["lw_down"]:
         stream.need(nc.tensor, ticket)
     wire.need(nc.tensor)
-    parts = ((0, OUT),) if m < 3 else ((0, HALF), (HALF, HALF))
-    for at, w in parts:
+    for h in range(2):
+        cols = slice(HALF * h, HALF * h + HALF)
         for r in range(8):
-            last = nc.tensor.matmul(a.bank(4, w, at=at), lhsT=t["lhid_all"][:, m, r, :], rhs=t["lw_down"][:, 4 * r + m, at : at + w], start=m + r == 0, stop=m + r == 10, skip_group_check=True)
+            last = nc.tensor.matmul(a.bank(4 + h, HALF), lhsT=t["lhid_all"][:, m, r, :], rhs=t["lw_down"][:, 4 * r + m, cols], start=m + r == 0, stop=m + r == 10, skip_group_check=True)
         if m == 3:
             s.pd.up(last)
 def finish(nc, a, t, s, x):
@@ -48,6 +48,6 @@
     for h in range(2):
         cols = slice(HALF * h, HALF * h + HALF)
         s.pd.wait(v, h + 1)
-        s.yt.wait(v, s.yt.up(v.tensor_tensor(out=t["lyt"][:, cols], in0=a.bank(4, HALF, at=HALF * h), in1=t["lm5"][:, cols], op=ALU.mult)))
+        s.yt.wait(v, s.yt.up(v.tensor_tensor(out=t["lyt"][:, cols], in0=a.bank(4 + h, HALF), in1=t["lm5"][:, cols], op=ALU.mult)))
         s.y.up(v.tensor_tensor(out=t["ly"][:, cols], in0=t["lx_all"][:, cols], in1=t["lyt"][:, cols], op=ALU.add))
 
~~~

The bank conflict should go, since each half has a bank of its own and pd 1 and pd 2 cover the reads. The kernel likely passes; a later hazard that the early stop hid, such as one at the output stores, remains possible.

~~~text
tile_stack_pe_gru_lumina.py: 49 modules, 2275 lines
Relative error of output 0 in the simulator: 3.136e-03
Relative error of output 1 in the simulator: 4.228e-03
Relative error of output 2 in the simulator: 4.836e-03
1 passed
~~~

The fix was run again with one part left out at a time (lines of the changed kernel):
- src/lumina/mlp.py:39: needed; without it: E   NameError: name 'h' is not defined
- src/lumina/mlp.py:42: needed; without it: E   NameError: name 'w' is not defined
- src/lumina/mlp.py:51: needed; without it: E   AssertionError: relative error 1.335002e-01 > 2e-2 in output 2

## Why

In src/lumina/mlp.py the changed down put all 384 output columns in PSUM bank 4. For the last chunk it raised pd after columns 0 to 191, then issued eight more matmuls into columns 192 to 383. finish waited for pd 1 and read the first half, with nothing ordering that read against those matmuls. Worker 1 raised PsumBankConflict on bank 4: DVE was synchronized with PE only through 2249, not 2253. The patch moved the second half to bank 5, and the check passed. It also split the first three chunks' matmuls, and no run changed the bank alone. An unordered vector read of one output part while the PE could still write the other failed with both in bank 4; the parts in banks 4 and 5 held.

Read before the verdict: src/lumina/plan.py:1-80, src/gru/section.py:1-80, src/common/arena.py:1-80, src/common/sems.py:1-80, lib/concourse/race_detector.pyi:20-90, src/schedule.py:26-84, src/lumina/fold.py:8-62.
